# Will this change to a Trainium2 kernel pass its check?

The kernel runs 3 model parts in a row (tinystar, lstm, stablelm) on the 8 cores of one Trainium2 chip. It is written with Tile and Bass and kept as a source tree under src/, which a build step joins into one file. The check builds it, runs it in the instruction-level simulator with the race detector on, and compares the outputs with a reference. The source before the change passes.

## The change

~~~diff
--- a/src/duet.py
+++ b/src/duet.py
@@ -1,5 +1,6 @@
 from src.common import norm
 from src.common.order import Section
+from src.common.types import Act
 from src.lstm import cell, project, start, steps
 from src.stablelm import attend, heads, load, output
 class Duet:
@@ -65,39 +66,50 @@
             if n == 3:
                 norm.power(lanes, c, sl, self.exchange.cc.last_trigger)
         with Section(lanes, "last_rows") as s:
+            s.act.mark(lanes.nc.scalar.activation(c.spark[:], c.minus_half[:], Act.Exp))
+            s.done(s.act, c.spark, c.minus_half)
             heads.spread(s, self.arena, self.c, self.sl)
             self.stream.pump(s, len(self.stream.loads) - self.stream.sent)
-            self.keys.turn(s, 32 - self.keys.next)
             self.project(3)(s)
         outputs.rows(self.exchange, ls, 3)
         outputs.store_tokens()
         outputs.store_rows()
-        with Section(lanes, "decode") as s:
-            d = attend.Decode(s, arena, c, sl)
-            d.prepare()
-            for g in range(4):
-                d.scores(g)
-            for g in range(4):
-                d.rows(g)
-                d.top(g)
-                if g:
-                    d.spread(g - 1)
-                d.weigh(g)
-            d.spread(3)
-            for g in range(3):
-                d.mix(g)
-            d.new_weights(0)
-            d.take(0)
-            d.take(1)
-            d.finish(0)
-            d.mix(3)
-            d.new_weights(1)
-            d.take(2)
-            d.take(3)
-            d.finish(1)
+        self.decode()
         for half in range(2):
             self.exchange.gather(sl.mixall[half][:].rearrange("p r u b -> p r (u b)"), sl.mixt[half][:].rearrange("p u b -> p (u b)"))
         for half in range(2):
             output.run(lanes, arena, c, sl, half)
         self.exchange.gather(sl.y2all[:], sl.y2[:])
+    def decode(self):
+        with Section(self.lanes, "decode") as s:
+            d = attend.Decode(s, self.arena, self.c, self.sl)
+            weights = lambda g: (d.rows(g), d.top(g), d.weigh(g))
+            d.prepare()
+            d.scores(0)
+            d.scores(1)
+            weights(0)
+            self.keys.turn(s, 24 - self.keys.next)
+            weights(1)
+            d.spread(0)
+            d.scores(2)
+            self.keys.turn(s, 4)
+            d.spread(1)
+            weights(2)
+            self.keys.turn(s, 4)
+            d.scores(3)
+            d.mix(0)
+            weights(3)
+            d.spread(2)
+            d.mix(1)
+            d.spread(3)
+            d.mix(2)
+            d.new_weights(0)
+            d.new_weights(1)
+            d.take(0)
+            d.take(1)
+            d.finish(0)
+            d.mix(3)
+            d.take(2)
+            d.take(3)
+            d.finish(1)
 
--- a/src/stablelm/attend.py
+++ b/src/stablelm/attend.py
@@ -13,6 +13,8 @@
     def scores(self, g):
         s, nc, p = self.s, self.nc, self.p
         ps = self.arena.bank(g)
+        for keys in p.keys[2 * g:2 * g + 2]:
+            s.claim(s.pe, ("turned", keys.name))
         for b in range(g * PER, (g + 1) * PER):
             keys = p.keys[b // CHUNK]
             for pair in range(2):
@@ -61,9 +63,11 @@
         s.dve.wait_self()
         src = p.back[:, g, :].rearrange("p (r s b) -> p r s b", r=2, s=2)
         out = p.px[g][:].rearrange("p r (h s) b -> p h r s b", s=2)
-        for h, (lane, do) in enumerate(((s.act, nc.scalar.copy), (s.dve, nc.vector.tensor_copy)) * 2):
+        for h in range(HEADS):
+            lane, do = (s.dve, nc.vector.tensor_copy) if h == 1 else (s.act, nc.scalar.copy)
             rows = slice(h * PER, (h + 1) * PER)
-            lane.wait(s.dve, s.dve.n if lane is s.act and h == 0 else 0)
+            if h == 0:
+                lane.wait(s.dve, s.dve.n)
             n = lane.mark(do(out[rows, h], src[rows]))
             self.spreads.setdefault(g, {})[lane] = n
         s.done(s.act, p.turned, p.stat, p.weights, p.back, p.px[g])
--- a/src/stablelm/keys.py
+++ b/src/stablelm/keys.py
@@ -24,6 +24,7 @@
             lane.wait(s.pe, k)
             self.copied[q] = (lane, lane.mark((nc.scalar.copy if lane is s.act else nc.vector.tensor_copy)(block, ps)))
             s.give(4 + q % 2, *self.copied[q])
+            s.give(("turned", tensor.name), *self.copied[q])
             s.done(s.pe, tensor, self.c.ident, self.arena.pairs[2])
             s.done(lane, tensor, self.arena.pairs[2])
         self.next += n
~~~

## Review

The change moves the key turns from the last_rows section into the decode section, adds claims on turned keys, and adds an exp activation. What does src/stablelm/attend.py do with banks, waits and done calls in lines 1-80?

~~~text
$ cat -n src/stablelm/attend.py | sed -n '1,80p'
1	from src.common.types import P, Act, Alu, Axis
2	from src.stablelm.config import CHUNK, E, GROUPS, HEADS, OWN, PER, SCALE
3	from src.stablelm.heads import regroup
4	class Decode:
5	    def __init__(self, s, arena, c, p):
6	        self.s, self.nc, self.arena, self.c, self.p = s, s.lanes.nc, arena, c, p
7	        self.scored, self.turned, self.weighed, self.spreads, self.mixed, self.taken = ({} for _ in range(6))
8	    def prepare(self):
9	        s, p = self.s, self.p
10	        for px in p.px:
11	            s.dve.mark(self.nc.vector.memset(px[:], 0.0))
12	        s.done(s.dve, *p.px)
13	    def scores(self, g):
14	        s, nc, p = self.s, self.nc, self.p
15	        ps = self.arena.bank(g)
16	        for b in range(g * PER, (g + 1) * PER):
17	            keys = p.keys[b // CHUNK]
18	            for pair in range(2):
19	                at = (2 * (b % PER) + pair) * 8
20	                last = nc.tensor.matmul(ps[:, at:at + 8], lhsT=keys[:, b % CHUNK, pair * P:(pair + 1) * P], rhs=p.qx[:, :, b],
21	                                        start=at == 0, stop=at == 504, skip_group_check=True)
22	        self.scored[g] = s.pe.mark(last)
23	        s.done(s.pe, p.qx, self.arena.pairs[g // 2], *p.keys[2 * g:2 * g + 2])
24	    def rows(self, g):
25	        s, nc, p = self.s, self.nc, self.p
26	        src = self.arena.bank(g).rearrange("p (b r h s) -> p h r s b", r=2, h=HEADS, s=2)
27	        out = p.quarters[:, g, :].rearrange("p (r s b) -> p r s b", r=2, s=2)
28	        for h, (lane, do) in enumerate(((s.act, nc.scalar.copy), (s.dve, nc.vector.tensor_copy)) * 2):
29	            rows = slice(h * PER, (h + 1) * PER)
30	            lane.wait(s.pe, self.scored[g])
31	            lane.mark(do(out[rows], src[rows, h]))
32	            s.done(lane, p.quarters, self.arena.pairs[g // 2])
33	        s.dve.wait(s.act, s.act.n)
34	        s.dve.wait_self()
35	        s.dve.mark(nc.vector.transpose(p.turned[:, g, :], p.quarters[:, g, :]))
36	    def top(self, g):
37	        s, nc, p = self.s, self.nc, self.p
38	        base = p.stat[:, 1, g:g + 1]
39	        s.dve.wait_self()
40	        s.dve.mark(nc.vector.reduce_max(base, p.turned[:, g, :], axis=Axis.X))
41	        s.dve.wait_self()
42	        self.turned[g] = s.dve.mark(nc.vector.tensor_scalar(base, base, p.stat[:, 0, g:g + 1], -SCALE, Alu.max, Alu.mult))
43	    def weigh(self, g):
44	        s, nc, p = self.s, self.nc, self.p
45	        col = lambda i: p.stat[:, i, g:g + 1]
46	        s.act.wait(s.dve, self.turned[g])
47	        s.act.mark(nc.scalar.activation(p.weights[:, g, :], p.turned[:, g, :], Act.Exp, bias=col(1), scale=SCALE, accum_out=col(3)))
48	        self.weighed[g] = s.act.mark(nc.scalar.activation(col(2), col(0), Act.Exp, bias=col(1), scale=SCALE))
49	    def spread(self, g):
50	        s, nc, p = self.s, self.nc, self.p
51	        col = lambda i: p.stat[:, i, g:g + 1]
52	        s.dve.wait(s.act, self.weighed[g])
53	        s.dve.mark(nc.vector.tensor_tensor(col(4), col(3), col(2), Alu.add))
54	        s.dve.wait_self()
55	        s.dve.mark(nc.vector.reciprocal(col(4), col(4)))
56	        s.dve.wait_self()
57	        s.dve.mark(nc.vector.tensor_scalar(p.weights[:, g, :], p.weights[:, g, :], col(4), None, Alu.mult))
58	        s.dve.mark(nc.vector.tensor_tensor(col(5), col(2), col(4), Alu.mult))
59	        s.dve.wait_self()
60	        s.dve.mark(nc.vector.transpose(p.back[:, g, :], p.weights[:, g, :]))
61	        s.dve.wait_self()
62	        src = p.back[:, g, :].rearrange("p (r s b) -> p r s b", r=2, s=2)
63	        out = p.px[g][:].rearrange("p r (h s) b -> p h r s b", s=2)
64	        for h, (lane, do) in enumerate(((s.act, nc.scalar.copy), (s.dve, nc.vector.tensor_copy)) * 2):
65	            rows = slice(h * PER, (h + 1) * PER)
66	            lane.wait(s.dve, s.dve.n if lane is s.act and h == 0 else 0)
67	            n = lane.mark(do(out[rows, h], src[rows]))
68	            self.spreads.setdefault(g, {})[lane] = n
69	        s.done(s.act, p.turned, p.stat, p.weights, p.back, p.px[g])
70	        s.done(s.dve, p.turned, p.stat, p.weights, p.back, p.px[g])
71	    def mix(self, g):
72	        s, nc, p = self.s, self.nc, self.p
73	        s.claim(s.pe, 4 + g)
74	        for lane, n in self.spreads[g].items():
75	            s.pe.wait(lane, n)
76	        ps = self.arena.bank(4 + g)[:, 0:8 * PER]
77	        for b in range(g * PER, (g + 1) * PER):
78	            values, at = p.values[b // CHUNK], b % PER * 8
79	            s.arrived(s.pe, values)
80	            for pair in range(2):
~~~

scores(g) writes bank g and reads keys 2g and 2g+1; mix(g) claims 4+g and writes bank 4+g. Which banks, copies and claims does src/stablelm/keys.py use in turn?

~~~text
$ cat -n src/stablelm/keys.py | sed -n '1,60p'
1	from src.common.types import P
2	from src.stablelm.config import CHUNK
3	BLOCK = 4
4	class Keys:
5	    def __init__(self, lanes, arena, c, p):
6	        self.nc, self.arena, self.c, self.p = lanes.nc, arena, c, p
7	        self.next, self.section, self.copied = 0, None, {}
8	    def turn(self, s, n, lanes=None):
9	        if self.section is not s:
10	            self.section, self.copied = s, {}
11	        nc, lanes = self.nc, lanes or (s.dve, s.act)
12	        for q in range(self.next, self.next + n):
13	            at, ps = q * BLOCK % CHUNK, self.arena.bank16(4 + q % 2)
14	            tensor = self.p.keys[q * BLOCK // CHUNK]
15	            block = tensor[:, at:at + BLOCK, :].rearrange("p b n -> p (b n)")
16	            lane = lanes[q % len(lanes)]
17	            s.arrived(s.pe, tensor)
18	            s.claim(s.pe, 4 + q % 2)
19	            if q - 2 in self.copied:
20	                s.pe.wait(*self.copied[q - 2])
21	            for i in range(8):
22	                last = nc.tensor.transpose(ps[:, i * P:(i + 1) * P], block[:, i * P:(i + 1) * P], self.c.ident[:])
23	            k = s.pe.mark(last)
24	            lane.wait(s.pe, k)
25	            self.copied[q] = (lane, lane.mark((nc.scalar.copy if lane is s.act else nc.vector.tensor_copy)(block, ps)))
26	            s.give(4 + q % 2, *self.copied[q])
27	            s.done(s.pe, tensor, self.c.ident, self.arena.pairs[2])
28	            s.done(lane, tensor, self.arena.pairs[2])
29	        self.next += n
~~~

How do give, claim, wait, mark and done in src/common/order.py record and satisfy an order?

~~~text
$ cat -n src/common/order.py | sed -n '1,80p'
1	class Lane:
2	    def __init__(self, engine, sem):
3	        self.engine, self.sem, self.n, self.seen = engine, sem, 0, {}
4	    def mark(self, inst, by=1):
5	        inst.then_inc(self.sem, by)
6	        self.n += by
7	        return self.n
8	    def wait(self, other, n):
9	        if n > self.seen.get(other, 0):
10	            self.engine.wait_ge(other.sem, n)
11	            self.seen[other] = n
12	    def wait_self(self):
13	        self.wait(self, self.n)
14	class Lanes:
15	    def __init__(self, tc):
16	        nc = tc.nc
17	        self.tc, self.nc = tc, nc
18	        self.pe = Lane(nc.tensor, tc.alloc_semaphore("lane_pe"))
19	        self.act = Lane(nc.scalar, tc.alloc_semaphore("lane_act"))
20	        self.dve = Lane(nc.vector, tc.alloc_semaphore("lane_dve"))
21	        self.pool = Lane(nc.gpsimd, tc.alloc_semaphore("lane_pool"))
22	        self.sp = Lane(nc.sync, None)
23	        self.dmas = []
24	    def dma(self, name):
25	        lane = Lane(None, self.tc.alloc_semaphore(name))
26	        self.dmas.append(lane)
27	        return lane
28	class Section:
29	    def __init__(self, lanes, name):
30	        self.lanes, self.name, self.keys, self.credits, self.arrivals = lanes, name, {}, {}, {}
31	        self.ends, self.hands = {}, []
32	        self.pe, self.act, self.dve, self.pool, self.sp = lanes.pe, lanes.act, lanes.dve, lanes.pool, lanes.sp
33	    def _all(self):
34	        return [self.pe, self.act, self.dve, self.pool, self.sp, *self.lanes.dmas]
35	    def __enter__(self):
36	        for lane in self._all():
37	            lane.n, lane.seen = 0, {}
38	        self.guard = self.lanes.tc.tile_critical(name=self.name, done=self.keys)
39	        self.guard.__enter__()
40	        return self
41	    def done(self, lane, *tensors):
42	        self.ends.setdefault(lane, {}).update((t.name, t) for t in tensors)
43	    def hand(self, lane, *tensors, skip=0):
44	        self.hands.append((lane, lane.n + skip, tensors))
45	    def give(self, what, lane, n=None):
46	        self.credits.setdefault(what, []).append((lane, lane.n if n is None else n))
47	    def claim(self, lane, *what):
48	        for one in what:
49	            for other, n in self.credits.pop(one, ()):
50	                lane.wait(other, n)
51	    def arrived(self, lane, tensor):
52	        for dma, n in self.arrivals.get(tensor.name, ()):
53	            lane.wait(dma, n)
54	    def load(self, lane, out, in_, *tensors, engine=None, run=None):
55	        cap = {"max_dma_last_dim": run} if run else {}
56	        n = lane.mark((engine or self.lanes.nc.sync).dma_start(out=out, in_=in_, **cap), 16)
57	        if tensors:
58	            self.done(lane, *tensors)
59	        return n
60	    def __exit__(self, *args):
61	        if args[0] is None:
62	            for lane, n, tensors in self.hands:
63	                self.keys.setdefault((lane.sem, min(n, lane.n)), []).extend(t[:] for t in tensors)
64	            for lane in self._all():
65	                if lane.n:
66	                    self.keys.setdefault((lane.sem, lane.n), []).extend(t[:] for t in self.ends.get(lane, {}).values())
67	        return self.guard.__exit__(*args)
~~~

turn uses bank 4+q%2, gives the copy as a credit, and resets its copied record per section; arrivals live in one section. Which turns are done before last_rows in src/duet.py?

~~~text
$ cat -n src/duet.py | sed -n '1,80p'
1	from src.common import norm
2	from src.common.order import Section
3	from src.lstm import cell, project, start, steps
4	from src.stablelm import attend, heads, load, output
5	class Duet:
6	    def __init__(self, lanes, arena, c, ls, sl, keys, stream, exchange):
7	        self.lanes, self.arena, self.c, self.ls, self.sl, self.stream, self.exchange = lanes, arena, c, ls, sl, stream, exchange
8	        self.keys = keys
9	        self.own = [lanes.dma(f"own{i}") for i in range(5)]
10	    def turn(self, n):
11	        return lambda s: self.keys.turn(s, n)
12	    def pump(self, n):
13	        return lambda s: self.stream.pump(s, n)
14	    def drive(self, i, quarters, step=(0, 1)):
15	        return lambda s: cell.drive(s, self.arena, self.c, self.ls, i, quarters, step)
16	    def second_drive(self, s):
17	        s.pe.wait(s.dve, s.dve.n)
18	        self.drive(0, range(4), (1,))(s)
19	    def by_step(self, n):
20	        return lambda s: s.give(("inputs", n // 2), s.dve, cell.by_step(s, s.dve, self.ls, n // 2, n % 2))
21	    def own_inputs(self, i):
22	        def piece(s):
23	            s.sp.wait(s.dve, s.dve.n)
24	            project.own_columns(s, self.c, self.ls, i, self.own[i])
25	        return piece
26	    def project(self, i):
27	        return lambda s: project.pair(s, self.arena, self.c, self.ls, i, 7)
28	    def first_rows(self, s):
29	        project.first_rows(s, self.arena, self.c, self.ls, 6)
30	    def statistics(self, s):
31	        heads.statistics(s, self.sl)
32	        load.own_input(s, self.c, self.sl, self.own[4])
33	    def turned(self, s):
34	        heads.turned(s, self.arena, self.c, self.sl)
35	    def qkv(self, part):
36	        return lambda s: heads.project(s, self.arena, self.c, self.sl, part)
37	    def rotate(self, s):
38	        heads.rotate(s, self.sl)
39	    def pieces(self):
40	        low, high = (0, 1), (2, 3)
41	        return (
42	            (self.pump(2), self.second_drive, self.own_inputs(0), self.by_step(2), self.by_step(3), self.drive(1, low)),
43	            (self.pump(2), self.own_inputs(1), self.drive(1, high), self.turn(3)),
44	            (self.pump(2), self.project(0), self.first_rows, self.by_step(4), self.by_step(5), self.drive(2, low)),
45	            (self.pump(2), self.own_inputs(2), self.drive(2, high), self.statistics, self.turn(3)),
46	            (self.pump(2), self.by_step(6), self.by_step(7), self.drive(3, low), self.turned),
47	            (self.pump(2), self.own_inputs(3), self.drive(3, high), self.qkv(0)),
48	            (self.pump(2), self.project(1), self.qkv(1)),
49	            (self.pump(2), self.project(2), self.qkv(2), self.rotate),
50	        )
51	    def sends(self):
52	        ls, sl, gather = self.ls, self.sl, self.exchange.gather
53	        inputs = lambda n: lambda: start.send_inputs(ls, self.exchange, n)
54	        rows = lambda i: lambda: self.outputs.rows(self.exchange, ls, i)
55	        tokens = lambda: self.outputs.tokens(self.exchange, ls)
56	        return ((inputs(4),), (inputs(5),), (lambda: gather(sl.x[:], ls.first[:]), inputs(6)), (inputs(7),), (rows(0),), (), (rows(1),),
57	                (rows(2), tokens))
58	    def run(self, x, outputs):
59	        self.outputs = outputs
60	        lanes, arena, c, ls, sl = self.lanes, self.arena, self.c, self.ls, self.sl
61	        start.turned(lanes, arena, c, ls, x, self.exchange)
62	        start.start_state(lanes, arena, c, ls)
63	        for n, (pieces, sends) in enumerate(zip(self.pieces(), self.sends())):
64	            steps.run(lanes, arena, c, ls, n, self.exchange, self.turn(5), pieces, sends)
65	            if n == 3:
66	                norm.power(lanes, c, sl, self.exchange.cc.last_trigger)
67	        with Section(lanes, "last_rows") as s:
68	            heads.spread(s, self.arena, self.c, self.sl)
69	            self.stream.pump(s, len(self.stream.loads) - self.stream.sent)
70	            self.keys.turn(s, 32 - self.keys.next)
71	            self.project(3)(s)
72	        outputs.rows(self.exchange, ls, 3)
73	        outputs.store_tokens()
74	        outputs.store_rows()
75	        with Section(lanes, "decode") as s:
76	            d = attend.Decode(s, arena, c, sl)
77	            d.prepare()
78	            for g in range(4):
79	                d.scores(g)
80	            for g in range(4):
~~~

turn depends on self.next and on BLOCK and CHUNK. Where in src are turns called?

~~~text
$ grep -rnE '\.turn\(|\.turn\b|CHUNK|PER\b|arrivals|spark|minus_half|pairs\[|\.bank\(|bank16' src
src/duet.py:11:        return lambda s: self.keys.turn(s, n)
src/duet.py:43:            (self.pump(2), self.own_inputs(1), self.drive(1, high), self.turn(3)),
src/duet.py:45:            (self.pump(2), self.own_inputs(2), self.drive(2, high), self.statistics, self.turn(3)),
src/duet.py:64:            steps.run(lanes, arena, c, ls, n, self.exchange, self.turn(5), pieces, sends)
src/duet.py:70:            self.keys.turn(s, 32 - self.keys.next)
src/tinystar/config.py:9:GROUPS, PER = 3, 4
src/tinystar/start.py:21:    ps = arena.bank16(6)[:, 0:2 * P]
src/tinystar/start.py:28:    s.done(s.act, p.maskt, arena.pairs[3])
src/tinystar/start.py:29:    s.done(s.pe, arena.pairs[3])
src/tinystar/start.py:47:        s.done(s.pe, arena.pairs[2], c.ident)
src/tinystar/start.py:48:        s.done(s.dve, arena.pairs[2])
src/tinystar/start.py:58:        s.done(s.pe, arena.pairs[2], c.ident)
src/tinystar/start.py:59:        s.done(s.dve, arena.pairs[2])
src/tinystar/project.py:4:from src.tinystar.config import B_A, B_KV, B_Q, D, E, G_A, HALF, HEADS, KT, PER, ROWS, SCALE
src/tinystar/project.py:11:        ps = arena.bank16(6 + h)
src/tinystar/project.py:12:        n = norm.turn(s, c, 6 + h, ps, [p.xn[:, k::KT] for k in range(3 * h, 3 * h + 3)], ready)
src/tinystar/project.py:25:    out = arena.bank(0)[:, 0:P]
src/tinystar/project.py:30:    s.done(s.dve, arena.pairs[0])
src/tinystar/project.py:31:    s.done(s.pe, p.wkv[l], arena.pairs[0])
src/tinystar/project.py:35:        out = arena.bank(2 + n)[:, 0:P]
src/tinystar/project.py:40:            dst = p.qt[0:E, h // PER, :].rearrange("p (m h i) -> p m h i", h=PER, i=ROWS)[:, :, h % PER, :]
src/tinystar/project.py:48:            s.done(lane, arena.pairs[1 + n // 2])
src/tinystar/project.py:50:    s.done(s.pe, p.ht, *arena.pairs[1:])
src/tinystar/project.py:57:            cached.turn(s, 3, (s.act,))
src/tinystar/project.py:64:            cached.turn(s, 4)
src/tinystar/ffn.py:11:        cols, out = slice(h * HALF, (h + 1) * HALF), arena.bank(2 + h)[:, 0:HALF]
src/tinystar/ffn.py:33:                last = nc.tensor.matmul(arena.bank(bank)[:, i * P:(i + 1) * P], lhsT=w[:, k, :], rhs=p.ht[:, k, :], start=k == 0, stop=k == KT - 1)
src/tinystar/ffn.py:41:            n = s.act.mark(nc.scalar.activation(p.hid[:, t, :], arena.bank(bank)[:, i * P:(i + 1) * P], Act.Gelu_apprx_tanh,
src/tinystar/ffn.py:54:        s.done(s.pe, p.mix, p.rows[l], c.ones, pairs[1], *(() if l else (c.ident,)))
src/tinystar/ffn.py:55:        s.done(s.dve, pairs[1], *p.x)
src/tinystar/ffn.py:59:            cached.turn(s, 3, (s.act,))
src/tinystar/ffn.py:64:        s.done(s.pe, p.ht, p.xn, pairs[0], pairs[2], pairs[3])
src/tinystar/ffn.py:65:        s.done(s.act, p.ht, p.hid, p.vec[l], pairs[0], pairs[2], pairs[3])
src/tinystar/ffn.py:70:        s.done(s.pe, p.hid, p.rows[l], pairs[1], c.ident, c.ones)
src/tinystar/ffn.py:72:        s.done(s.dve, p.ht, p.vec[l], pairs[1], pairs[3], *p.x)
src/tinystar/attend.py:4:from src.tinystar.config import E, GROUPS, JT, PER, ROWS, upper
src/tinystar/attend.py:25:        ps = self.arena.bank16(7)
src/tinystar/attend.py:40:            out = self.arena.bank(b // 4 if m > 1 else 2)
src/tinystar/attend.py:46:        ps = self.arena.bank(0, 2) if m > 1 else self.arena.bank(2)
src/tinystar/attend.py:53:        return self.arena.bank(4 + n % 2)
(154 lines in all)
~~~

The duet lines show two turn(3) pieces and turn(5) handed to steps.run, and line 70 turns what is left of the 32 in last_rows. How many times does src/lstm/steps.py run turn(5), and is the count above 15 before decode?

~~~text
$ cat -n src/lstm/steps.py | sed -n '1,80p'
1	from src.common.order import Section
2	from src.lstm import cell
3	def run(lanes, arena, c, p, n, exchange, wait, pieces, after):
4	    i, t = divmod(n, 2)
5	    with Section(lanes, f"step{n}") as s:
6	        if n == 0:
7	            state = p.h0t
8	            first, ready = cell.back(s, arena, p, 0, 0, state)
9	            wait(s)
10	            ready, _ = (cell.by_step(s, s.dve, p, 0, k) for k in range(2))
11	            s.pe.wait(s.dve, ready)
12	            cell.drive(s, arena, c, p, 0, range(4), (0,))
13	            first = ready = s.pe.n
14	            s.done(s.pe, state)
15	        else:
16	            state = p.state[(n - 1) // 2]
17	            first, ready = cell.back(s, arena, p, i, t, state[:, (n - 1) % 2])
18	            s.hand(s.pe, state)
19	        cell.advance(s, arena, p, i, t, ready)
20	        s.sp.wait(s.pe, first)
21	        for piece in pieces:
22	            piece(s)
23	    exchange.gather(p.state[i][:, t], p.send[t][:])
24	    for piece in after:
25	        piece()
~~~

Step 0 alone calls the wait argument, so turn(5) plus two turn(3) give 11 in Duet. scores(0) and scores(1) need the first 16 turns. Which other callers share the same Keys object under the name cached, and how many turns do they make?

~~~text
$ grep -rnE 'cached|Keys\(|Duet\(|keys\.next|\.turn\(' src
src/duet.py:11:        return lambda s: self.keys.turn(s, n)
src/duet.py:43:            (self.pump(2), self.own_inputs(1), self.drive(1, high), self.turn(3)),
src/duet.py:45:            (self.pump(2), self.own_inputs(2), self.drive(2, high), self.statistics, self.turn(3)),
src/duet.py:64:            steps.run(lanes, arena, c, ls, n, self.exchange, self.turn(5), pieces, sends)
src/duet.py:70:            self.keys.turn(s, 32 - self.keys.next)
src/tinystar/project.py:12:        n = norm.turn(s, c, 6 + h, ps, [p.xn[:, k::KT] for k in range(3 * h, 3 * h + 3)], ready)
src/tinystar/project.py:53:def run(lanes, arena, c, p, l, cached):
src/tinystar/project.py:57:            cached.turn(s, 3, (s.act,))
src/tinystar/project.py:64:            cached.turn(s, 4)
src/tinystar/ffn.py:45:def run(lanes, arena, c, p, l, cached, stream, loads):
src/tinystar/ffn.py:59:            cached.turn(s, 3, (s.act,))
src/tinystar/attend.py:150:                a.turn(g, j)
src/schedule.py:40:    keys = Keys(lanes, arena, c, sl)
src/schedule.py:51:        Duet(lanes, arena, c, ls, sl, keys, stream, exchange).run(ts.x, outputs)
src/stablelm/heads.py:15:        n = norm.turn(s, c, 6 + h, ps, [p.xn[:, k * P:(k + 1) * P] for k in range(4 * h, 4 * h + 4)], ready[h])
~~~

Which sections and order hold the decode, the stream and the tinystar layers in src/schedule.py?

~~~text
$ cat -n src/schedule.py | sed -n '1,80p'
1	from src.common.arena import Arena
2	from src.common.consts import Consts
3	from src.common.exchange import Exchange
4	from src.common.order import Lanes, Section
5	from src.common.stream import Stream
6	from src.duet import Duet
7	from src.outputs import Outputs
8	from src.lstm import load as lstm_load
9	from src.lstm.config import STEPS
10	from src.lstm.plan import Plan as LstmPlan
11	from src.stablelm import load as stablelm_load
12	from src.stablelm.keys import Keys
13	from src.stablelm.plan import Plan as StablelmPlan
14	from src.tinystar import layers as tinystar
15	from src.tinystar import load as tinystar_load
16	from src.tinystar.plan import Plan as TinystarPlan
17	SENDS = 2 + STEPS + STEPS + 1 + 1 + STEPS // 2 + 2 + 1
18	def all_loads(ins, c, ts, ls, sl):
19	    first, second = tinystar_load.loads(ins, ts, 0), tinystar_load.loads(ins, ts, 1)
20	    halves = stablelm_load.cache(sl.keys, ins["stablelm_k_past"], 2)
21	    keys = [halves[i:i + 2] for i in range(0, len(halves), 2)]
22	    values = stablelm_load.cache(sl.values, ins["stablelm_v_past"], 2)
23	    w_q, w_k, w_v, w_o = stablelm_load.weights(ins, sl)
24	    slots = ts.slots.tensors
25	    for load in values[12:14]:
26	        load.over(sl.w[2])
27	    w_back, w_in, h0a, h0b, c0, *rest = lstm_load.loads(ins, c, ls)
28	    start = [c0.over(slots[6]), *rest, w_v.over(slots[6]), h0a.over(slots[0]), w_q.over(slots[0]), h0b.over(slots[1]), w_k.over(slots[1])]
29	    wkv, w_q1, w_o1 = second[:3]
30	    return [*first, wkv, *keys[0], w_q1, w_o1, *keys[1], *second[3:9], w_back, w_in, *keys[2], *keys[3], *second[9:], *keys[4], *start,
31	            *(half for pair in keys[5:] for half in pair), *values, w_o]
32	def run(tc, ins, outs):
33	    nc = tc.nc
34	    arena, lanes = Arena(nc), Lanes(tc)
35	    ts, ls, sl = TinystarPlan(arena), LstmPlan(arena), StablelmPlan(arena)
36	    outputs = Outputs(nc, outs)
37	    c = Consts(lanes, arena)
38	    stream = Stream(lanes)
39	    stream.add(all_loads(ins, c, ts, ls, sl))
40	    keys = Keys(lanes, arena, c, sl)
41	    buffers = [*(t[:] for t in (*ts.kvall, *ls.xt, *ls.state, sl.x, *sl.mixall, sl.y2all)), *outputs.buffers()]
42	    vectors = lanes.dma("sl_vectors")
43	    with Exchange(tc, SENDS, buffers) as exchange:
44	        def between():
45	            with Section(lanes, "sl_small") as s:
46	                stablelm_load.small(s, ins, sl, vectors)
47	        def before_last():
48	            with Section(lanes, "sl_columns") as s:
49	                stablelm_load.columns(s, arena, c, sl, 4)
50	        tinystar.run(lanes, arena, c, ts, stream, exchange, ins, between, before_last, keys)
51	        Duet(lanes, arena, c, ls, sl, keys, stream, exchange).run(ts.x, outputs)
52	    nc.sync.dma_start(out=outs[2][:, :], in_=sl.y2all[:].rearrange("b r n -> b (r n)"))
~~~

The cached turns are 3 and 4 in tinystar/project.py and 3 in ffn.py, under conditions that the grep did not show. Which layers reach turn 3 and turn 4 in src/tinystar/project.py?

~~~text
$ cat -n src/tinystar/project.py | sed -n '50,70p'
50	    s.done(s.pe, p.ht, *arena.pairs[1:])
51	    s.done(s.dve, p.qt, p.vec[l])
52	    s.done(s.act, p.qt, p.vec[l])
53	def run(lanes, arena, c, p, l, cached):
54	    norm.power(lanes, c, p)
55	    with Section(lanes, f"project{l}") as s:
56	        if l:
57	            cached.turn(s, 3, (s.act,))
58	        tiles = normed(s, arena, c, p, l, G_A, B_A)
59	        s.done(s.dve, p.mv, p.xn, *p.x)
60	        keys_values(s, arena, p, l, tiles)
61	        s.done(s.pe, p.xn, c.ident)
62	        queries(s, arena, p, l, p.slots.take(), tiles)
63	        if l:
64	            cached.turn(s, 4)
65	        s.done(s.dve, p.ht, p.rstd)
66	        s.done(s.act, p.ht)
~~~

Under which layer does the turn 3 of src/tinystar/ffn.py run?

~~~text
$ cat -n src/tinystar/ffn.py | sed -n '45,74p'
45	def run(lanes, arena, c, p, l, cached, stream, loads):
46	    pairs = arena.pairs
47	    with Section(lanes, f"out{l}") as s:
48	        w_o = p.slots.take()
49	        residual(s, arena, c, p, l, p.mix, [w_o], 0, lambda k: None)
50	        warm(s, arena, 0, c.ident[:], w_o[:, 0, 0:512], 0 if l else 7)
51	        p.slots.free(s, w_o)
52	        stream.pump(s, loads[0])
53	        norm.finish_stats(s, p, EPS)
54	        s.done(s.pe, p.mix, p.rows[l], c.ones, pairs[1], *(() if l else (c.ident,)))
55	        s.done(s.dve, pairs[1], *p.x)
56	    norm.power(lanes, c, p)
57	    with Section(lanes, f"ffn{l}") as s:
58	        if l:
59	            cached.turn(s, 3, (s.act,))
60	        tiles = normed(s, arena, c, p, l, G_M, B_M)
61	        s.done(s.dve, p.mv, p.xn)
62	        ups = [p.slots.take() for _ in range(4)]
63	        groups = up(s, arena, p, l, ups, tiles)
64	        s.done(s.pe, p.ht, p.xn, pairs[0], pairs[2], pairs[3])
65	        s.done(s.act, p.ht, p.hid, p.vec[l], pairs[0], pairs[2], pairs[3])
66	        stream.pump(s, loads[1])
67	        downs = [p.slots.take() for _ in range(4)]
68	        residual(s, arena, c, p, l, p.hid, downs, D, lambda k: s.pe.wait(s.act, groups[k // 4]))
69	        p.slots.free(s, *downs)
70	        s.done(s.pe, p.hid, p.rows[l], pairs[1], c.ident, c.ones)
71	        norm.finish_stats(s, p, EPS)
72	        s.done(s.dve, p.ht, p.vec[l], pairs[1], pairs[3], *p.x)
~~~

Layers past 0 turn 3, 4 and 3 blocks. How many layers are there, and which calls does src/tinystar/layers.py make per layer?

~~~text
$ cat -n src/tinystar/layers.py | sed -n '1,30p'
1	from src.tinystar import attend, ffn, project, start
2	from src.tinystar.config import E, LAYERS
3	def run(lanes, arena, c, p, stream, exchange, ins, between, before_last, keys):
4	    gap, vectors = start.run(lanes, arena, c, p, stream, ins)
5	    for l in range(LAYERS):
6	        project.run(lanes, arena, c, p, l, keys)
7	        exchange.gather(p.kvall[l][:], p.kv[:])
8	        if l == 0:
9	            start.later(lanes, arena, c, p, ins, gap, vectors)
10	        attend.run(lanes, arena, c, p, l, stream, (7, 12)[l])
11	        if l == 0:
12	            start.second_vectors(lanes, arena, c, p)
13	            lanes.nc.gpsimd.memset(p.qt[E:E + 1, :, :], 0.0)
14	            between()
15	        else:
16	            before_last()
17	        ffn.run(lanes, arena, c, p, l, keys, stream, ((1, 8), (1, 12))[l])
~~~

Two layers give 10 turns from layer 1, plus 11 in Duet, so 21 precede decode. Question for the check: do the 11 turns left for decode keep every access ordered?

## Verdict

1. The change moves the remaining turns from last_rows into decode, interleaves groups, moves one quarter copy of spread from DVE to ACT, and adds an exp on spark.
2. Unturned keys weigh most. Layer 1 turns 3+4+3=10, Duet 5+3+3=11, so 21 precede decode. scores(0) and scores(1) need blocks 0-15. turn(3) reaches 24 before scores(2), and 4+4 reach 32 before scores(3).
3. The section edge ordered copies before scores. Now keys.py gives each copy under the key's name and scores claims both tensors; order.py:47-50 waits for each credit.
4. Turns and mix(0), mix(1) share banks 4 and 5. keys.py:26 gives the copy, attend.py:73 claims it; scores use banks 0-3.
5. In spread ACT waits once for the DVE transpose before its copies; mix waits for both lanes.
6. Each wait names an earlier mark, so no cycle is seen. The load of the new order on Tile's scheduler was not read; a refusal is unlikely.

Forecast: passes.

## The check

~~~text
tile_stack_tinystar_lstm_stablelm.py: 34 modules, 1553 lines
Relative error of output 0 in the simulator: 4.693e-03
Relative error of output 1 in the simulator: 4.977e-03
Relative error of output 2 in the simulator: 6.113e-03
1 passed
~~~

## What the pass rests on

The check passed, as the verdict said, which does not show what carries the safety. The count and the claims on turned keys were read as the decisive lines. Does taking the claim out of scores make the check fail, and on which engines and tile?

The claim on ("turned", keys.name) in scores makes PE wait for the DVE and ACT copies of the turns now in decode that write turned blocks back into the key tiles. In turn, PE waits for a copy only when the same bank is used again, two blocks later, so blocks 22 and 23, the last before scores(2), have no wait for their copies. Without the claim, the matmuls of scores(2) on sl_k5, and those of scores(3) on sl_k7, can read blocks while the copies write them: a data race is likely.

~~~diff
--- a/src/stablelm/attend.py
+++ b/src/stablelm/attend.py
@@ -13,8 +13,6 @@
     def scores(self, g):
         s, nc, p = self.s, self.nc, self.p
         ps = self.arena.bank(g)
-        for keys in p.keys[2 * g:2 * g + 2]:
-            s.claim(s.pe, ("turned", keys.name))
         for b in range(g * PER, (g + 1) * PER):
             keys = p.keys[b // CHUNK]
             for pair in range(2):
~~~

The race detector should stop the run with a RaceCondition, likely on sl_k5, between a PE matmul of scores(2) in src/stablelm/attend.py and the DVE or ACT copy at line 25 of src/stablelm/keys.py.

~~~text
tile_stack_tinystar_lstm_stablelm.py: 34 modules, 1551 lines
E   concourse.bass_interp.WorkerRaceCondition: Worker process crashed during simulation: 1 (exit code 1), 2 (exit code 1), 3 (exit code 1), 4 (exit code 1), 5 (exit code 1), 6 (exit code 1), 7 (exit code 1), 8 (exit code 1)
E   Worker 1 raised bass_rust.RaceCondition: Single-core race (core 0)
E   READ(timed_kernel/sl_k5_196) without proper synchronization with prior op WRITE(timed_kernel/sl_k5_196) which is DVE instruction #266, but this READ is only synchronized with DVE instructions through #265.
E   Prior Instruction I-3411 : DVE TensorCopy wait:S[lane_pe]>=259 out=[dt.bfloat16@timed_kernel/sl_k5_196_set+2048:[[4096, 128], [1, 1024]]] in=[dt.bfloat16@banks45_set:[[2048, 128], [1, 1024]]]  update:S[lane_dve]++1 layer=timed_kernel
E   Current Instruction I-3499 :  PE Matmult out=[dt.float32@banks23_set+384:[[1024, 128], [1, 8]]] in=[dt.bfloat16@timed_kernel/sl_qx_216_set+88:[[1024, 128], [128, 8]], dt.bfloat16@timed_kernel/sl_k5_196_set+2048:[[4096, 128], [1, 128]]] start_tensor_calc=False stop_tensor_calc=False tile_size=(128, 128) tile_position=(0, 0)  layer=timed_kernel
E   Prior WRITE AP: PhysicalAccessPattern(ap=[[4096, 128], [1, 1024]], offset=2048, dtype=dt.bfloat16, dynamic_ap_info=None, memref='timed_kernel/sl_k5_196', memsetref='timed_kernel/sl_k5_196_set', shape_register=None, bass_ap=None)
E   Current READ AP: PhysicalAccessPattern(ap=[[4096, 128], [1, 128]], offset=2048, dtype=dt.bfloat16, dynamic_ap_info=None, memref='timed_kernel/sl_k5_196', memsetref='timed_kernel/sl_k5_196_set', shape_register=None, bass_ap=None)
E   Shadow view of prior WRITE:2057
E   Shadow view of current READ:2047
E   Prior Instruction Traceback:
E     File "test_sim_stack_tinystar_lstm_stablelm.py", line 1161, in test_tile_stack_tinystar_lstm_stablelm
E       _rtest()
E     File "test_sim_stack_tinystar_lstm_stablelm.py", line 867, in test_tile_stack_tinystar_lstm_stablelm
E       _ret = tile_stack_tinystar_lstm_stablelm_kernel(tc, ins, outs)
E     File "src/main.py:9, in tile_stack_tinystar_lstm_stablelm_kernel
E       schedule__run(tc, ins, outs)
E     File "src/schedule.py:51, in schedule__run
E       duet__Duet(lanes, arena, c, ls, sl, keys, stream, exchange).run(ts.x, outputs)
E     File "src/duet.py:77, in run
E       self.decode()
E     File "src/duet.py:91, in decode
E       self.keys.turn(s, 24 - self.keys.next)
E     File "src/stablelm/keys.py:25, in turn
E       self.copied[q] = (lane, lane.mark((nc.scalar.copy if lane is s.act else nc.vector.tensor_copy)(block, ps)))
E   Current Instruction Traceback:
E     File "test_sim_stack_tinystar_lstm_stablelm.py", line 1161, in test_tile_stack_tinystar_lstm_stablelm
E       _rtest()
E     File "test_sim_stack_tinystar_lstm_stablelm.py", line 867, in test_tile_stack_tinystar_lstm_stablelm
E       _ret = tile_stack_tinystar_lstm_stablelm_kernel(tc, ins, outs)
E     File "src/main.py:9, in tile_stack_tinystar_lstm_stablelm_kernel
E       schedule__run(tc, ins, outs)
E     File "src/schedule.py:51, in schedule__run
E       duet__Duet(lanes, arena, c, ls, sl, keys, stream, exchange).run(ts.x, outputs)
E     File "src/duet.py:77, in run
E       self.decode()
E     File "src/duet.py:94, in decode
E       d.scores(2)
E     File "src/stablelm/attend.py:20, in scores
E       last = nc.tensor.matmul(ps[:, at:at + 8], lhsT=keys[:, b % stablelm_config__CHUNK, pair * common_types__P:(pair + 1) * common_types__P], rhs=p.qx[:, :, b],
E   caused by RuntimeError: in instruction I-3499: OpDebugInfo(OpDebugInfoData { op_name: None, tensorizer_id: None, filename: Some("tile_stack_tinystar_lstm_stablelm.py"), lineno: Some(549), bass_funcname: Some("stablelm_attend__Decode.scores"), kernel_name: Some("test_tile_stack_tinystar_lstm_stablelm:timed_kernel"), 
E   (The other workers' errors are in this exception's `raised`, and on stderr.)
1 failed
~~~

## Why

The turns now in decode write their blocks back into key tiles that scores reads on PE. In src/stablelm/keys.py each DVE or ACT copy is given as a credit under the tile's name, and scores in src/stablelm/attend.py claims it, which makes PE wait on lane_dve or lane_act. The changed kernel passed. Without that claim the check stopped with RaceCondition: a PE matmul of scores(2) read sl_k5 while synchronized with DVE only through instruction 265, and the copy was 266. The runs do not isolate the bank 4 and 5 claims, the 21 turns before decode or the new spread order.

To carry away: scores held where the turns lay in earlier sections, and where the last 11 shared its section with their copies claimed; with those copies unclaimed, scores(2) raced.

Read before the verdict: src/stablelm/attend.py:1-80, src/stablelm/keys.py:1-60, src/common/order.py:1-80, src/duet.py:1-80, src/lstm/steps.py:1-80, src/schedule.py:1-80, src/tinystar/project.py:50-70, src/tinystar/ffn.py:45-74, src/tinystar/layers.py:1-30.
